# Will this change to a Trainium2 kernel pass its check?

The kernel runs 3 model parts in a row (unet, mamba780, pythia1b) on the 8 cores of one Trainium2 chip. It is written with Tile and Bass and kept as a source tree under src/, which a build step joins into one file. The check builds it, runs it in the instruction-level simulator with the race detector on, and compares the outputs with a reference. The source before the change passes.

## The change

~~~diff
--- a/src/mamba/config.py
+++ b/src/mamba/config.py
@@ -11,5 +11,5 @@
 }
 GA, TV, TP, PARAM_ROWS = 0, 12, 24, 32
 ORDER = (2, 0, 1)
-PG, Z, DT, U, WO, END = 34, 40, 46, 52, 58, 59
+PG, Z, DT, U, WO, END = 32, 38, 44, 50, 56, 57
 
--- a/src/pythia/attn.py
+++ b/src/pythia/attn.py
@@ -56,7 +56,7 @@
     for b in range(24):
         t = FIRST + b
         for e in range(2):
-            pe.matmul(out[:, t : t + 1], m["KT"][:, e, 128 * b : 128 * b + 128], m["qT"][:, e, t : t + 1], start=e == 0, stop=e == 1)
+            pe.matmul(out[:, t : t + 1], m["KT"][:, b, e], m["qT"][:, e, t : t + 1], start=e == 0, stop=e == 1)
     pe.wait_ge(s.dve, dve)
     for e in range(2):
         mm = pe.matmul(kit.ps[6][0:32, 256:257], m["prod"][:, e], m["onesf"][:, 0:1], start=e == 0, stop=e == 1)
--- a/src/pythia/cache.py
+++ b/src/pythia/cache.py
@@ -1,21 +1,21 @@
 from src.pythia.config import K
 def turn(kit, n, groups, banks):
     nc, m, s = kit.nc, kit.m, kit.s
+    flat = m["KT"].rearrange("p b e r -> p (b e r)")
     nc.tensor.wait_ge(s.ring[K % 8], 16 * (K // 8 + 1))
     nc.tensor.wait_ge(s.act, n.act)
     nc.tensor.wait_ge(s.dve, n.dve)
     for i, group in enumerate(groups):
         ps = kit.psb(banks[i % 2])
-        e, j = divmod(8 * group, 24)
         if i >= 2:
             nc.tensor.wait_ge(*((s.dve, n.dve + i // 2) if i % 2 else (s.act, n.act + i // 2)))
         for k in range(8):
-            mm = nc.tensor.transpose(ps[:, 128 * k : 128 * k + 128], m["pK"][:, j + k, 128 * e : 128 * e + 128], m["identb"])
+            b, e = divmod(8 * group + k, 2)
+            mm = nc.tensor.transpose(ps[:, 128 * k : 128 * k + 128], m["pK"][:, b, 128 * e : 128 * e + 128], m["identb"])
         mm.then_inc(s.pe)
         engine = nc.vector if i % 2 else nc.scalar
         engine.wait_ge(s.pe, n.pe + i + 1)
-        out = m["KT"][:, e].rearrange("q (p j) -> q j p", j=24)[:, j : j + 8]
-        ps = ps.rearrange("q (j p) -> q j p", j=8)
+        out = flat[:, 1024 * group : 1024 * group + 1024]
         (nc.vector.tensor_copy(out, ps).then_inc(s.dve) if i % 2 else nc.scalar.copy(out, ps).then_inc(s.act))
     k = len(groups)
     return n._replace(pe=n.pe + k, act=n.act + (k + 1) // 2, dve=n.dve + k // 2)
--- a/src/pythia/config.py
+++ b/src/pythia/config.py
@@ -17,5 +17,5 @@
 }
 PARAMS = (("g_a", 16), ("b_a", 16), ("g_m", 16), ("b_m", 16), ("b_o", 16), ("b_down", 16), ("b_up", 8))
 GA, BA, GM, BM, BO, BD, BU = 0, 16, 32, 48, 64, 80, 96
-K, V, QKV, UP, OUT, DOWN, END = 32, 33, 59, 62, 66, 67, 71
+K, V, QKV, UP, OUT, DOWN, END = 57, 58, 59, 62, 66, 67, 71
 
--- a/src/pythia/plan.py
+++ b/src/pythia/plan.py
@@ -8,7 +8,7 @@
     ("pk", 118912, (128, 16, 256), BF16, U_IN, P_QKV),
     ("pv", 127104, (128, 16, 256), BF16, U_IN, P_QKV),
     ("pup", 135296, (128, 16, 1024), BF16, U_IN, P_FF),
-    ("KT", 15360, (128, 2, 3072), BF16, U_O, P_AT),
+    ("KT", 15360, (128, 24, 2, 128), BF16, U_O, P_AT),
     ("pwo", 86144, (128, 2, 2048), BF16, M_SSD, P_FF),
     ("pdB", 94336, (128, 1, 2048), BF16, M_SSD, P_FF),
     ("pdA", 51200, (128, 2, 2048), BF16, M_SSD, P_FF),
--- a/src/pythia/weights.py
+++ b/src/pythia/weights.py
@@ -2,8 +2,7 @@
 from src.pythia.config import PARAMS, QKV
 def cache(kit, name, at):
     src = kit.ins["pythia1b_" + {"pK": "k_past", "pV": "v_past"}[name]]
-    src = src.rearrange("b one r e -> (b one r) e").rearrange("(p j) e -> p j e", p=128) if name == "pK" else src.rearrange("b one r e -> r (b one) e")
-    return stream.issue(kit, at, [(kit.m[name], src)])
+    return stream.issue(kit, at, [(kit.m[name], src.rearrange("b one r e -> r (b one) e"))])
 def dealt(tensor):
     return tensor.rearrange("(p t) c -> p t c", p=128)
 def first(kit):
--- a/src/schedule.py
+++ b/src/schedule.py
@@ -7,7 +7,7 @@
 from src.pythia import cache, norm
 from src.pythia import plan as pythia_plan
 from src.pythia import weights as pythia_weights
-from src.pythia.config import END, K, OUT, V
+from src.pythia.config import END, OUT, V
 from src.unet import attn, conv, intake, output, weights
 from src.unet import plan as unet_plan
 GRANTS = 8
@@ -15,19 +15,21 @@
 def early_loads(kit):
     recv = kit.s.recv
     weights.convs(kit)
+    stream.hold(kit, recv[2], 64)
     weights.projections(kit)
-    stream.hold(kit, recv[2], 64)
-    pythia_weights.cache(kit, "pK", K)
+    stream.hold(kit, recv[2], 112)
+    at = mamba_weights.run(kit)
+    pythia_weights.cache(kit, "pK", at)
+    stream.hold(kit, recv[5], 48)
     pythia_weights.cache(kit, "pV", V)
-    stream.hold(kit, recv[2], 112)
-    mamba_weights.run(kit)
-    stream.hold(kit, recv[5], 48)
     pythia_weights.first(kit)
 def unet(kit, n):
     n = consts.build(kit, n)
     early_loads(kit)
-    n = intake.run(kit, n, (mamba_weights.params, pythia_weights.parameters))
+    n = intake.run(kit, n)
+    mamba_weights.params(kit)
     n = conv.first(kit, n)
+    pythia_weights.parameters(kit)
     n = conv.second(kit, n)
     n = attn.run(kit, n)
     n = cache.turn(kit, n, range(3), (2, 6))
--- a/src/unet/intake.py
+++ b/src/unet/intake.py
@@ -54,12 +54,10 @@
     g.tensor_copy(m["po"][:, :, 0:1], mine[:, :, bass.ds(core, 1)]).then_inc(s.pool)
     g.tensor_copy(m["po"][:, :, 1:2], mine[:, :, bass.ds(core // 4 + 8, 1)]).then_inc(s.pool)
     return n._replace(pe=n.pe + 1, dve=n.dve + 1, pool=n.pool + 2)
-def run(kit, n, loads):
+def run(kit, n):
     nc, m, s = kit.nc, kit.m, kit.s
     g = nc.gpsimd
     n = own(kit, n)
-    for load in loads:
-        load(kit)
     n = parameters(kit, n)
     nc.tensor.wait_ge(s.pool, consts.GROUPS)
     n = groupnorm.affine(kit, n, m["pc"][:, G1], m["pc"][:, B1], m["aff"][:, 0], kit.ps[7][:, 256:264], EPS, 1)
~~~

## Review

The change reorders weight loads, changes the layout of the key cache and its transposed copy and renumbers stream positions. What does src/schedule.py show of the order of loads, holds and stages around early_loads?

~~~text
$ cat -n src/schedule.py | sed -n '1,80p'
1	from src.common import consts, exchange, pe, stream
2	from src.common.kit import N
3	from src.mamba import block, handover, out, prenorm, proj
4	from src.mamba import plan as mamba_plan
5	from src.mamba import weights as mamba_weights
6	from src.pythia import block as pythia_block
7	from src.pythia import cache, norm
8	from src.pythia import plan as pythia_plan
9	from src.pythia import weights as pythia_weights
10	from src.pythia.config import END, K, OUT, V
11	from src.unet import attn, conv, intake, output, weights
12	from src.unet import plan as unet_plan
13	GRANTS = 8
14	ROWS = [*consts.ROWS, *unet_plan.ROWS, *mamba_plan.ROWS, *pythia_plan.ROWS]
15	def early_loads(kit):
16	    recv = kit.s.recv
17	    weights.convs(kit)
18	    weights.projections(kit)
19	    stream.hold(kit, recv[2], 64)
20	    pythia_weights.cache(kit, "pK", K)
21	    pythia_weights.cache(kit, "pV", V)
22	    stream.hold(kit, recv[2], 112)
23	    mamba_weights.run(kit)
24	    stream.hold(kit, recv[5], 48)
25	    pythia_weights.first(kit)
26	def unet(kit, n):
27	    n = consts.build(kit, n)
28	    early_loads(kit)
29	    n = intake.run(kit, n, (mamba_weights.params, pythia_weights.parameters))
30	    n = conv.first(kit, n)
31	    n = conv.second(kit, n)
32	    n = attn.run(kit, n)
33	    n = cache.turn(kit, n, range(3), (2, 6))
34	    n = output.run(kit, n)
35	    return cache.turn(kit, n, range(3, 6), (2, 6))
36	def settle(kit, n):
37	    g, s = kit.nc.gpsimd, kit.s
38	    for lane, count in ((6, 64), (5, 64), (7, 16), (0, 128)):
39	        g.wait_ge(s.recv[lane], count)
40	    g.wait_ge(s.sent, n.sent)
41	    g.wait_ge(s.gone, 16 * GRANTS)
42	    for i in range(8):
43	        g.wait_ge(s.ring[i], 16 * ((END - 1 - i) // 8 + 1))
44	    g.sem_inc(s.settled, 1)
45	def run(kit):
46	    s, m, done = kit.s, kit.m, {}
47	    with kit.tc.tile_critical(name="all", done=done):
48	        n = unet(kit, N())
49	        turned = n.pe
50	        n = norm.setup(kit, n)
51	        n = prenorm.setup(kit, n)
52	        pe.warm(kit, 1, 20)
53	        n = block.project(kit, n)
54	        stream.hold(kit, s.pe, turned)
55	        at = pythia_weights.rest(kit, "pwo", OUT)
56	        at = pythia_weights.rest(kit, "pdB", at)
57	        for name, group in (("pdA", 8), ("pdC", 17)):
58	            stream.hold(kit, s.pe, n.pe - proj.PE_END + group)
59	            at = pythia_weights.rest(kit, name, at)
60	        n = block.scan(kit, n)
61	        values = n.pool - 4
62	        rows = n
63	        n, qkv = pythia_block.project(kit, n)
64	        stream.hold(kit, s.pe, qkv.pe)
65	        pythia_weights.rest(kit, "pdD", at)
66	        n = pythia_block.attend(kit, n, qkv, values)
67	        settle(kit, n)
68	        done[s.act, rows.act] = [m["y0n"]]
69	        done[s.pool, rows.pool] = [m["y0n"]]
70	        done[s.act, n.act] = done[s.dve, n.dve] = [m["orow"]]
71	        done[s.pool, n.pool] = []
72	        done[s.settled, 1] = [ap for name, ap in m.items() if name not in ("y0n", "orow")] + kit.ps
73	    handover.store(kit)
74	    for b in range(3):
75	        out.store(kit, b)
76	    kit.nc.sync.dma_start(out=kit.outs[2], in_=m["orow"])
~~~

The change renumbers positions in the load stream. Which lines of src/ define or use the stream, its ring semaphores and its hold function?

~~~text
$ grep -rnE 'stream\.|s\.ring|ring\b' src
src/mamba/proj.py:10:        kit.nc.tensor.wait_ge(kit.s.ring[load % 8], 16 * (load // 8 + 1))
src/mamba/weights.py:21:        at = stream.issue(kit, at, by_tiles(dst, src))
src/mamba/weights.py:23:    return stream.issue(kit, at, [(m["mwo"].rearrange("p (r k) c -> p r (k c)", k=3), wo)])
src/mamba/out.py:20:    pe.wait_ge(s.ring[WO % 8], 16 * (WO // 8 + 1))
src/pythia/attn.py:9:        pe.wait_ge(s.ring[load % 8], 16 * (load // 8 + 1))
src/pythia/attn.py:105:    nc.tensor.wait_ge(s.ring[V % 8], 16 * (V // 8 + 1))
src/pythia/weights.py:6:    return stream.issue(kit, at, [(kit.m[name], src)])
src/pythia/weights.py:11:    at = stream.issue(kit, QKV, [(m["p" + n], dealt(ins["pythia1b_w_" + n])) for n in "qkv"])
src/pythia/weights.py:13:    return stream.issue(kit, at, [(m["pup"][:, 4 * i : 4 * i + 4], src[:, 4 * i : 4 * i + 4]) for i in range(4)])
src/pythia/weights.py:17:    src = {"pwo": stream.rows(ins["pythia1b_w_o"]), "pdA": down[:, 0:2], "pdB": down[:, 2:3], "pdC": down[:, 3:5], "pdD": down[:, 5:8]}
src/pythia/weights.py:18:    return stream.issue(kit, at, [(m[name], src[name])])
src/pythia/ffn.py:8:        pe.wait_ge(s.ring[load % 8], 16 * (load // 8 + 1))
src/pythia/ffn.py:43:        pe.wait_ge(s.ring[load % 8], 16 * (load // 8 + 1))
src/pythia/ffn.py:51:    pe.wait_ge(s.ring[OUT % 8], 16 * (OUT // 8 + 1))
src/pythia/cache.py:4:    nc.tensor.wait_ge(s.ring[K % 8], 16 * (K // 8 + 1))
src/schedule.py:19:    stream.hold(kit, recv[2], 64)
src/schedule.py:22:    stream.hold(kit, recv[2], 112)
src/schedule.py:24:    stream.hold(kit, recv[5], 48)
src/schedule.py:43:        g.wait_ge(s.ring[i], 16 * ((END - 1 - i) // 8 + 1))
src/schedule.py:54:        stream.hold(kit, s.pe, turned)
src/schedule.py:58:            stream.hold(kit, s.pe, n.pe - proj.PE_END + group)
src/schedule.py:64:        stream.hold(kit, s.pe, qkv.pe)
src/common/kit.py:19:        self.ring = [tc.alloc_semaphore(f"ring{i}") for i in range(RING)]
src/common/stream.py:5:    q, ring = engine or kit.nc.sync, kit.s.ring
src/common/stream.py:9:            q.wait_ge(ring[i % RING], 16 * (i // RING))
src/common/stream.py:10:        q.dma_start(out=dst, in_=src).then_inc(ring[i % RING], 16)
src/unet/intake.py:13:    nc.tensor.wait_ge(s.ring[X], 16)
src/unet/output.py:11:    pe.wait_ge(s.ring[WO % 8], 16 * (WO // 8 + 1))
src/unet/attn.py:24:            pe.wait_ge(s.ring[load % 8], 16 * (load // 8 + 1))
src/unet/conv.py:54:        pe.wait_ge(s.ring[(load + i) % 8], 16 * ((load + i) // 8 + 1))
src/unet/weights.py:6:    stream.issue(kit, X, [(m["xo"], ins["unet_x"].rearrange("(b p) c -> p b c", p=128))])
src/unet/weights.py:21:    return stream.issue(kit, at, [(d.rearrange("p t c -> p (t c)"), s) for d, s in loads])
src/unet/weights.py:26:        stream.hold(kit, kit.s.recv[lane], 32)
src/unet/weights.py:35:    return stream.issue(kit, at, loads)
src/unet/weights.py:42:    return stream.issue(kit, at, [(kit.m["wo"], src)])
src/build.py:6:module's names by string (globals(), getattr on a module), assignments to another module's names.
~~~

In src/schedule.py, lines 15-25 issue convs, projections, hold, pK, pV, hold, mamba, hold, first; cache.py line 4 waits on position K, and stream.py lines 5-10 issue on nc.sync by default. How does src/common/stream.py number positions and implement hold?

~~~text
$ cat -n src/common/stream.py | sed -n '1,40p'
1	from src.common.kit import RING
2	def hold(kit, sem, value):
3	    kit.nc.sync.wait_ge(sem, value)
4	def issue(kit, first, loads, engine=None):
5	    q, ring = engine or kit.nc.sync, kit.s.ring
6	    loads = list(loads)
7	    for i, (dst, src) in enumerate(loads, first):
8	        if i >= RING:
9	            q.wait_ge(ring[i % RING], 16 * (i // RING))
10	        q.dma_start(out=dst, in_=src).then_inc(ring[i % RING], 16)
11	    return first + len(loads)
12	def rows(tensor):
13	    return tensor.rearrange("(t p) c -> p t c", p=128)
~~~

In stream.py lines 7-10, position i, from RING on, waits on ring[i % RING] at 16*(i // RING) before its own increment by 16; lines 2-3 make hold a wait on nc.sync. Which loads, positions and engines do run and params in src/mamba/weights.py use?

~~~text
$ cat -n src/mamba/weights.py | sed -n '1,45p'
1	from concourse import bass
2	from src.common import stream
3	from src.mamba.config import GA, PG, TP, TV
4	def by_tiles(dst, src):
5	    head = src[0:1280].rearrange("(r x) c -> r x c", x=160)
6	    yield dst[:, 0:8], head[:, 0:128].rearrange("r x c -> x r c")
7	    for a in range(2):
8	        yield dst[:, 8 + a], head[:, 128 + 16 * a : 144 + 16 * a]
9	    yield dst[:, 10], src[1280:1408]
10	    yield dst[0:96, 11], src[1440:1536]
11	    yield dst[96:128, 11], src[1408:1440]
12	def run(kit):
13	    m, ins, core = kit.m, kit.ins, kit.core["sync"]
14	    u, at = ins["mamba780_w_u"], PG
15	    for dst, src in (
16	        (m["mpg"], u[:, 3072:3328]),
17	        (m["mz"][:, :, 0:384], ins["mamba780_w_z"]),
18	        (m["mz"][:, :, 384:390], ins["mamba780_w_dt"][:, bass.ds(core * 6, 6)]),
19	        (m["mu"], u[:, bass.ds(core * 384, 384)]),
20	    ):
21	        at = stream.issue(kit, at, by_tiles(dst, src))
22	    wo = ins["mamba780_w_o"].rearrange("(r p k) c -> p r (k c)", p=128, k=3)
23	    return stream.issue(kit, at, [(m["mwo"].rearrange("p (r k) c -> p r (k c)", k=3), wo)])
24	PARAM_LOADS = 6 + 2 + 4
25	def params(kit):
26	    nc, m, ins = kit.nc, kit.m, kit.ins
27	    core, rows = nc.scalar.partition_id(), m["mrows"]
28	    g, taps = ins["mamba780_g_a"], ins["mamba780_taps"]
29	    head = g[0:1280].rearrange("(r x) -> r x", x=160)
30	    loads = [(rows[GA : GA + 8], head[:, 0:128])]
31	    loads += [(rows[GA + 8 + a : GA + 9 + a], head[:, 128 + 16 * a : 144 + 16 * a].unsqueeze(0)) for a in range(2)]
32	    loads += [(rows[GA + 10 : GA + 11], g[1280:1408].unsqueeze(0))]
33	    loads += [(rows[GA + 11 : GA + 12, 0:96], g[1440:1536].unsqueeze(0)), (rows[GA + 11 : GA + 12, 96:128], g[1408:1440].unsqueeze(0))]
34	    loads += [(rows[TV : TV + 12], taps[:, bass.ds(core * 384, 384)].rearrange("j (t k) -> j t k", k=128))]
35	    loads += [(rows[TP : TP + 8], taps[:, 3072:3328].rearrange("j (t k) -> j t k", k=128))]
36	    loads += [(m["gob"], ins["mamba780_g_o"].rearrange("(p k) -> p k", k=3))]
37	    loads += [(m[dst], ins["mamba780_" + n].partition_broadcast(128)) for dst, n in (("dtb", "dt_bias"), ("alog", "a_log"), ("skp", "skip"))]
38	    for dst, src in loads:
39	        nc.scalar.dma_start(out=dst, in_=src).then_inc(kit.s.par[2], 16)
~~~

by_tiles in src/mamba/weights.py lines 6-11 yields six loads for each of four tensors and line 23 one more, so PG 32 gives 57 for pK. The hazards are pK now behind recv[2] 112, projections behind recv[2] 64, pV behind recv[5] 48, and parameters later. src/mamba/weights.py line 39 increments par[2] from nc.scalar loads, which the change issues later. Which lines of src/ wait on or count the par semaphores?

~~~text
$ grep -rnE 'par\[|PARAM_LOADS|\.par\b' src
src/mamba/weights.py:24:PARAM_LOADS = 6 + 2 + 4
src/mamba/weights.py:39:        nc.scalar.dma_start(out=dst, in_=src).then_inc(kit.s.par[2], 16)
src/mamba/prenorm.py:4:from src.mamba.weights import PARAM_LOADS
src/mamba/prenorm.py:8:    nc.tensor.wait_ge(s.par[2], 16 * PARAM_LOADS)
src/mamba/prenorm.py:12:    nc.scalar.wait_ge(s.par[2], 16 * PARAM_LOADS)
src/mamba/prenorm.py:35:        a.dma_start(out=m["dup"][96 + 16 * i : 112 + 16 * i], in_=x[0:16, 8 + i]).then_inc(s.par[3], 16)
src/mamba/prenorm.py:41:            v.wait_ge(s.par[3], 32)
src/pythia/norm.py:3:from src.pythia.weights import PARAM_LOADS
src/pythia/norm.py:7:    nc.vector.wait_ge(s.par[4], 16 * PARAM_LOADS)
src/pythia/attn.py:3:from src.pythia.weights import PARAM_LOADS
src/pythia/attn.py:10:    pe.wait_ge(s.par[4], 16 * PARAM_LOADS)
src/pythia/weights.py:19:PARAM_LOADS = len(PARAMS) + 5
src/pythia/weights.py:29:        nc.scalar.dma_start(out=dst, in_=src).then_inc(kit.s.par[4], 16)
src/common/kit.py:18:        self.par = [tc.alloc_semaphore(f"par{i}") for i in range(5)]
src/unet/intake.py:35:    nc.tensor.wait_ge(s.par[0], 16 * k)
src/unet/intake.py:47:    nc.tensor.wait_ge(s.par[1], 112)
src/unet/conv.py:52:    pe.wait_ge(s.par[1], 112)
src/unet/weights.py:9:        q.dma_start(out=m["urow"][i : i + 1], in_=row(name)).then_inc(kit.s.par[0], 16)
src/unet/weights.py:11:        q.dma_start(out=m[dst][i : i + 1], in_=row(name)).then_inc(kit.s.par[1], 16)
src/unet/weights.py:14:        q.dma_start(out=m["hrow"][10 * i : 10 * i + 10], in_=vec).then_inc(kit.s.par[1], 16)
~~~

The semaphores par[2] and par[4] are awaited in src/mamba/prenorm.py lines 8 and 12, src/pythia/norm.py line 7 and src/pythia/attn.py line 10. schedule.py lines 19 and 22 hold recv[2] at 64 and 112. In src/unet/conv.py, which sends does each round make, and how many credits do they depend on?

~~~text
$ cat -n src/unet/conv.py | sed -n '40,119p'
40	    nc, m, s = kit.nc, kit.m, kit.s
41	    nc.tensor.matmul(out, m["sel4"], m["rp"], start=True, stop=False)
42	    for b in range(4 if residual else 0):
43	        nc.tensor.matmul(out[:, 128 * b : 128 * b + 128], m["xo"][:, b, 128:160], m["identb"], start=False, stop=False)
44	    bias(kit, out, row, slice(128, 160), 512, start=False, stop=True).then_inc(s.pe)
45	def run(kit, n, rnd, name, load, residual):
46	    nc, m, s = kit.nc, kit.m, kit.s
47	    v, pe, a, g = nc.vector, nc.tensor, nc.scalar, nc.gpsimd
48	    w, row = m[name], m[name.replace("c", "crow")]
49	    (_, cut), _ = share.parts(rnd)
50	    banks = [kit.ps[i] for i in BANKS[rnd - 1]]
51	    p0, p1, rem = banks[0][:, 0:cut], banks[2][:, 0 : 512 - cut], banks[3][0:32]
52	    pe.wait_ge(s.par[1], 112)
53	    for i in range(6):
54	        pe.wait_ge(s.ring[(load + i) % 8], 16 * ((load + i) // 8 + 1))
55	    part(kit, w, row, p0, 0, cut, range(10), residual, n.act - 8).then_inc(s.pe)
56	    rest(kit, w, banks[1], n.act - 4)
57	    part(kit, w, row, p1, cut, 512, range(4), residual)
58	    pe.wait_ge(s.dve, n.dve + 3)
59	    total(kit, row, rem, residual)
60	    part(kit, w, row, p1, cut, 512, range(4, 10), residual).then_inc(s.pe)
61	    pe_warm.warm(kit, IDLE[rnd - 1], 4)
62	    v.wait_ge(s.sent, n.sent)
63	    v.wait_ge(s.pe, n.pe + 1)
64	    v.tensor_copy(m["hs"][:, 0:cut], p0).then_inc(s.dve)
65	    v.bn_stats(m["bn"][:, 0, 0:6], p0).then_inc(s.dve)
66	    v.wait_ge(s.pe, n.pe + 2)
67	    v.tensor_copy(m["rp"], banks[1]).then_inc(s.dve)
68	    v.wait_ge(s.pe, n.pe + 3)
69	    v.tensor_copy(m["hr"], rem).then_inc(s.dve)
70	    v.bn_stats(m["bn"][0:32, 1, 0:6], rem).then_inc(s.dve)
71	    at = groupnorm.moments(kit, n._replace(dve=n.dve + 5), 1, 1).dve
72	    g.wait_ge(s.credit[0], 16 * rnd)
73	    g.wait_ge(s.dve, n.dve + 1)
74	    share.main(kit, rnd, 0)
75	    g.wait_ge(s.dve, n.dve + 4)
76	    share.rem(kit, rnd, 0)
77	    share.rem(kit, rnd, 1)
78	    a.wait_ge(s.sent, n.sent)
79	    a.wait_ge(s.pe, n.pe + 4)
80	    a.copy(m["hs"][:, cut:512], p1).then_inc(s.act)
81	    g.wait_ge(s.act, n.act + 1)
82	    share.main(kit, rnd, 1)
83	    v.wait_ge(s.act, n.act + 1)
84	    v.bn_stats(m["bn"][:, 0, 6:12], m["hs"][:, cut:512]).then_inc(s.dve)
85	    n = groupnorm.moments(kit, n._replace(pe=n.pe + 4, act=n.act + 1, dve=at + 1), 0, 2)
86	    gain, shift = ((G2, B2), (G3, B3))[rnd - 1]
87	    n = groupnorm.affine(kit, n, m["pc"][:, gain], m["pc"][:, shift], m["aff"][:, rnd], banks[4], EPS, IDLE[rnd - 1])
88	    pe_warm.warm(kit, IDLE[rnd - 1], 16)
89	    g.wait_ge(s.dve, n.dve)
90	    share.affine(kit, rnd)
91	    return n._replace(sent=n.sent + (144 if rnd == 2 else 96))
92	def first(kit, n):
93	    n = run(kit, n, 1, "c1", C1, False)
94	    n = share.normalize(kit, n, 1)
95	    n = share.silu(kit, n, 1)
96	    kit.nc.gpsimd.wait_ge(kit.s.dve, n.dve)
97	    exchange.grant(kit, 0, [kit.m["G"]])
98	    return n
99	def second(kit, n):
100	    nc, m, s = kit.nc, kit.m, kit.s
101	    n = run(kit, n, 2, "c2", C2, True)
102	    (_, cut), _ = share.parts(2)
103	    banks = [kit.ps[i] for i in BANKS[1]]
104	    nc.scalar.wait_ge(s.dve, n.dve)
105	    for dst, ps in ((m["x2"][:, 0:cut], banks[0][:, 0:cut]), (m["x2"][:, cut:512], banks[2][:, 0 : 512 - cut]), (m["x2r"], banks[3][0:32])):
106	        nc.scalar.copy(dst, ps).then_inc(s.act)
107	    return share.normalize(kit, n._replace(act=n.act + 3), 2)
~~~

pV now stands behind recv[5] 48. In which order does src/unet/output.py do its waits, matmuls and sends, and what raises recv[5]?

~~~text
$ cat -n src/unet/output.py | sed -n '1,60p'
1	from src.common import exchange
2	from src.common.kit import ALU
3	from src.unet import conv
4	from src.unet.config import WO
5	def project(kit, n):
6	    nc, m, s = kit.nc, kit.m, kit.s
7	    pe, w = nc.tensor, m["wo"]
8	    mine, other = kit.ps[0], kit.ps[3][0:32]
9	    pe.wait_ge(s.recv[2], 128)
10	    pe.wait_ge(s.recv[3], 16)
11	    pe.wait_ge(s.ring[WO % 8], 16 * (WO // 8 + 1))
12	    for t in range(8):
13	        g = slice(32 * (t % 4), 32 * (t % 4) + 32)
14	        mm = pe.matmul(kit.ps[1][g], w[:, t, 128:160], m["Gm"][:, t, 0:512], start=t < 4, stop=t >= 4)
15	    mm.then_inc(s.pe)
16	    nc.scalar.wait_ge(s.pe, n.pe + 1)
17	    nc.scalar.copy(m["rp"], kit.ps[1]).then_inc(s.act)
18	    conv.bias(kit, mine, m["urow_o"], slice(0, 128), 512, start=True, stop=False)
19	    for t in range(8):
20	        pe.matmul(mine, w[:, t, 0:128], m["Gm"][:, t, 0:512], start=False, stop=False)
21	    pe.wait_ge(s.act, n.act + 1)
22	    pe.matmul(other, m["sel4"], m["rp"], start=True, stop=False)
23	    conv.bias(kit, other, m["urow_o"], slice(128, 160), 512, start=False, stop=False)
24	    pe.wait_ge(s.recv[4], 16)
25	    for out, cols in ((mine, slice(0, 128)), (other, slice(128, 160))):
26	        for t in (8, 9):
27	            mm = pe.matmul(out, w[:, t, cols], m["Gm"][:, 4 * t - 32 : 4 * t - 28, 512:640], start=False, stop=t == 9)
28	        mm.then_inc(s.pe)
29	def run(kit, n):
30	    nc, m, s = kit.nc, kit.m, kit.s
31	    v, g = nc.vector, nc.gpsimd
32	    project(kit, n)
33	    v.wait_ge(s.sent, n.sent)
34	    for group, dst, ps, x in (
35	        (2, m["hs"][:, 0:384], kit.ps[0][:, 0:384], m["x2"][:, 0:384]),
36	        (3, m["hr"], kit.ps[3][0:32], m["x2r"]),
37	        (3, m["hs"][:, 384:512], kit.ps[0][:, 384:512], m["x2"][:, 384:512]),
38	    ):
39	        v.wait_ge(s.pe, n.pe + group)
40	        v.tensor_tensor(dst, ps, x, ALU.add).then_inc(s.dve)
41	    g.wait_ge(s.credit[2], 16)
42	    for lane, lo, hi, first in ((5, 0, 384, 1), (6, 384, 512, 3)):
43	        g.wait_ge(s.dve, n.dve + first)
44	        exchange.send(kit, lane, m["G0"][:, 0:8, lo:hi], m["hs"][:, lo:hi])
45	        g.wait_ge(s.dve, n.dve + 2)
46	        exchange.send_rem(kit, lane, m["G0"][:, :, lo:hi], m["hr"][:, lo:hi])
47	    return n._replace(pe=n.pe + 3, act=n.act + 1, dve=n.dve + 3, sent=n.sent + 96)
~~~

The output.py order is waits on recv[2] 128 at line 9, then sends on lanes 5 and 6 at lines 42-46, so recv[5] reaches 48 only after projections are used. Which lanes does src/unet/share.py send on in rounds 0 to 2?

~~~text
$ grep -rnE . src/unet/share.py
1:from src.common import exchange
2:from src.common.kit import ACT, ALU
3:from src.unet.config import SPLIT
4:COUNT = (32, 64, 112)
5:CHUNKS = (0, 2, 4, 7, 10)
6:def parts(rnd):
7:    return (0, SPLIT[rnd]), (SPLIT[rnd], 512)
8:def chunk(t):
9:    return 1 + (t >= 2) + (t >= 4) + (t >= 7)
10:def send_main(kit, rnd, lane, dst, src):
11:    (exchange.send_woven if rnd < 2 else exchange.send)(kit, lane, dst[:, 0:8], src)
12:def send_rem(kit, rnd, lane, dst, src):
13:    if rnd < 2:
14:        exchange.send_woven(kit, lane, dst[:, 8:10], src)
15:    else:
16:        exchange.send_rem(kit, lane, dst, src)
17:def affine(kit, rnd):
18:    aff, dst = kit.m["aff"][:, rnd], kit.m["AF"][:, rnd]
19:    send_main(kit, rnd, 2, dst, aff[:, 0])
20:    send_rem(kit, rnd, 2, dst, aff[0:32, 1])
21:def main(kit, rnd, i):
22:    lo, hi = parts(rnd)[i]
23:    send_main(kit, rnd, i, kit.m["G"][:, :, lo:hi], kit.m["hs"][:, lo:hi])
24:def rem(kit, rnd, i):
25:    lo, hi = parts(rnd)[i]
26:    send_rem(kit, rnd, i, kit.m["G"][:, :, lo:hi], kit.m["hr"][:, lo:hi])
27:def normalize(kit, n, rnd):
28:    v, m, s = kit.nc.vector, kit.m, kit.s
29:    af = m["AF"][:, rnd]
30:    v.wait_ge(s.recv[2], COUNT[rnd])
31:    for i, (lo, hi) in enumerate(parts(rnd)):
32:        v.wait_ge(s.recv[i], COUNT[rnd])
33:        for t in range(10):
34:            v.tensor_scalar(m["hp"][:, t, 2 + lo : 2 + hi], m["G"][:, t, lo:hi], af[:, t, 0:1], af[:, t, 1:2], ALU.mult, ALU.add).then_inc(s.dve)
35:    return n._replace(dve=n.dve + 20)
36:def silu(kit, n, rnd):
37:    a, m, s = kit.nc.scalar, kit.m, kit.s
38:    for i, (lo, hi) in enumerate(parts(rnd)):
39:        for c in range(4):
40:            a.wait_ge(s.dve, n.dve - 20 + 10 * i + CHUNKS[c + 1])
(43 lines in all)
~~~

share.py line 4 puts recv[2] at 32, 64 and 112 after rounds 0 to 2, all before attn, so the holds need no projection weight. The change moves ring positions of the mamba loads to 32 to 56, and src/mamba/proj.py line 10 waits ring[load % 8] for a load that its callers name. Do its lines take PG, Z, DT and U from config with six loads each, so that every new position is awaited?

~~~text
$ cat -n src/mamba/proj.py | sed -n '1,75p'
1	from src.common import exchange
2	from src.common.kit import ACT, ALU
3	from src.mamba import prenorm
4	from src.mamba.config import DT, PG, U, Z
5	PE_END, ACT_END, DVE_END, POOL_END = 22, 26, 32, 3
6	Z_PE, Z_ACT, Z_DVE = {2: 4, 0: 6, 1: 8}, {2: 3, 0: 5, 1: 6}, {2: 2, 0: 4, 1: 5}
7	Z_BANK = {2: 2, 0: 3, 1: 4}
8	def weights(kit, first):
9	    for load in range(first, first + 6):
10	        kit.nc.tensor.wait_ge(kit.s.ring[load % 8], 16 * (load // 8 + 1))
11	def tile(kit, bank, w, lo, xg_at=None):
12	    nc, m, s = kit.nc, kit.m, kit.s
13	    for t in range(12):
14	        if xg_at is not None:
15	            nc.tensor.wait_ge(s.dve, xg_at + t)
16	        mm = nc.tensor.matmul(kit.ps[bank][:, 0:384], w[:, t, lo : lo + 128], m["xg"][:, t], start=t == 0, stop=t == 11)
17	    mm.then_inc(s.pe)
18	def gate(kit, b):
19	    nc, m = kit.nc, kit.m
20	    for t in range(12):
21	        mm = nc.tensor.matmul(kit.ps[Z_BANK[b]][:, 0:390], m["xg"][:, t, 128 * b : 128 * b + 128], m["mz"][:, t, 0:390], start=t == 0, stop=t == 11)
22	    mm.then_inc(kit.s.pe)
23	def conv(kit, bank, k):
24	    nc, m = kit.nc, kit.m
25	    for j in range(4):
26	        mm = nc.tensor.matmul(kit.ps[bank][:, 0:384], m["dg"][:, 4 * k + j], m["up"][:, k, j : j + 384], start=j == 0, stop=j == 3)
27	    mm.then_inc(kit.s.pe)
28	def turn(kit, bank, k, chunks):
29	    nc, m = kit.nc, kit.m
30	    for i, b in enumerate(chunks):
31	        mm = nc.tensor.transpose(kit.psb(bank)[:, 128 * i : 128 * i + 128], m["uS"][:, k, 128 * b : 128 * b + 128], m["identb"])
32	    mm.then_inc(kit.s.pe)
33	def decays(kit, banks, b):
34	    nc, m = kit.nc, kit.m
35	    for i, bank in enumerate(banks):
36	        for h in range(3):
37	            ps = kit.ps[bank][:, 128 * h : 128 * h + 128]
38	            for half in range(2):
39	                col = 6 * b + 3 * i + h
40	                nc.tensor.matmul(ps, m["dAb"][:, half, col : col + 1].to_broadcast([128, 128]), m["trib"], start=half == 0, stop=False)
41	            mm = nc.tensor.matmul(ps, m["identb"], m["fence"], start=False, stop=True)
42	        mm.then_inc(kit.s.pe)
43	def run_pe(kit, n, xg_at):
44	    nc, m, s = kit.nc, kit.m, kit.s
45	    pe = nc.tensor
46	    act, dve = (lambda k: pe.wait_ge(s.act, n.act + k)), (lambda k: pe.wait_ge(s.dve, n.dve + k))
47	    weights(kit, PG)
48	    act(0)
49	    tile(kit, 0, m["mpg"], 0, xg_at)
50	    prenorm.row(kit, n._replace(pe=n.pe + 1))
51	    tile(kit, 1, m["mpg"], 128)
52	    weights(kit, Z)
53	    weights(kit, DT)
54	    gate(kit, 2)
55	    dve(1)
56	    conv(kit, 5, 3)
57	    gate(kit, 0)
58	    dve(3)
59	    act(1)
60	    conv(kit, 6, 4)
61	    gate(kit, 1)
62	    weights(kit, U)
63	    tile(kit, 0, m["mu"], 0)
64	    act(4)
65	    for b in range(3):
66	        part = slice(128 * b, 128 * b + 128)
67	        mm = pe.matmul(kit.ps[7][:, part], m["uS"][:, 3, part], m["uS"][:, 4, part], start=True, stop=True)
68	    mm.then_inc(s.pe)
69	    turn(kit, 5, 3, (0, 1))
70	    tile(kit, 1, m["mu"], 128)
71	    dve(7)
72	    flat = m["dA"].rearrange("p b h -> p (b h)")
73	    pe.matmul(kit.ps[6][:, 0:18], m["tri"], flat, start=True, stop=True)
74	    pe.matmul(kit.ps[6][:, 32:50], m["onesf"][:, 0:1].to_broadcast([128, 128]), flat, start=True, stop=True).then_inc(s.pe)
75	    dve(8)
~~~

proj.py lines 8-10 and 47-62 await six loads each from PG, Z, DT and U, so 32 to 55 are awaited, with WO at 56 in out.py line 20; config lines move PG to 32 in step with issue. Does src/unet/config.py place WK and WO so that projections end at position 31?

~~~text
$ grep -rnE 'WK|WQ|WV|WO|C1|C2|X =|past|END' src/unet/config.py
17:X, C1, C2, WK, WQ, WV, WO, END = 0, 1, 7, 13, 19, 25, 31, 32
~~~

unet/config.py ends at 31. turn waits ring K on the tensor engine and copies with scalar and vector. Which waits stand on the tensor engine between turn's copies and the KT matmuls in pythia/attn.py, and do they cover scalar and vector copies?

~~~text
$ cat -n src/pythia/attn.py | sed -n '1,66p'
1	from src.common.kit import ACT, ALU, AX
2	from src.pythia.config import FIRST, QKV, V
3	from src.pythia.weights import PARAM_LOADS
4	def project(kit, n, ready):
5	    nc, m, s = kit.nc, kit.m, kit.s
6	    v, pe = nc.vector, nc.tensor
7	    outs = (("pq", kit.ps[5][:, 0:256]), ("pk", kit.ps[5][:, 256:512]), ("pv", kit.ps[6][:, 0:256]))
8	    for load in range(QKV, QKV + 3):
9	        pe.wait_ge(s.ring[load % 8], 16 * (load // 8 + 1))
10	    pe.wait_ge(s.par[4], 16 * PARAM_LOADS)
11	    for t in range(16):
12	        pe.wait_ge(s.dve, ready - 15 + t)
13	        g = slice(32 * (t % 4), 32 * (t % 4) + 32)
14	        for i, (w, ps) in enumerate(outs):
15	            if w != "pk":
16	                pe.matmul(ps[g], m["hA"][:, t], m[w][:, t], start=t < 4, stop=False, skip_group_check=True)
17	            else:
18	                pe.matmul(ps[g], m["hA"][:, t], m[w][:, t], start=False, stop=False, skip_group_check=True)
19	    for i, (w, ps) in enumerate(outs):
20	        row = m["brow"][:, 256 * i : 256 * i + 256]
21	        mm = pe.matmul(ps[0:32], m["ones"][0:1, 0:32], row, start=False, stop=True, skip_group_check=True)
22	    mm.then_inc(s.pe)
23	    qk = kit.ps[5].rearrange("p (i e) -> p i e", i=2)
24	    lo, hi = qk[:, :, 0:32], qk[:, :, 32:64]
25	    cos, sin = (m["cs"][:, i : i + 1].to_broadcast([128, 2, 32]) for i in range(2))
26	    v.wait_ge(s.pe, n.pe + 1)
27	    for i, (a, b) in enumerate(((lo, cos), (hi, sin), (hi, cos), (lo, sin))):
28	        v.tensor_tensor(m["rt"][:, i], a, b, ALU.mult).then_inc(s.dve)
29	    v.tensor_copy(m["qkvp"][:, 0:2, 64:256], qk[:, :, 64:256]).then_inc(s.dve)
30	    v.wait_ge(s.dve, n.dve + 4)
31	    v.tensor_tensor(m["qkvp"][:, 0:2, 0:32], m["rt"][:, 0], m["rt"][:, 1], ALU.subtract).then_inc(s.dve)
32	    v.tensor_tensor(m["qkvp"][:, 0:2, 32:64], m["rt"][:, 2], m["rt"][:, 3], ALU.add).then_inc(s.dve)
33	    nc.scalar.wait_ge(s.pe, n.pe + 1)
34	    nc.scalar.copy(m["qkvp"][:, 2], kit.ps[6][:, 0:256]).then_inc(s.act)
35	    return n._replace(pe=n.pe + 1, act=n.act + 1, dve=n.dve + 7)
36	def combine(kit, n, act, dve):
37	    nc, m, s = kit.nc, kit.m, kit.s
38	    v = nc.vector
39	    flat, ps = m["qkvp"].rearrange("p k e -> p (k e)"), kit.ps[4][:, 0:192]
40	    nc.tensor.wait_ge(s.act, act)
41	    nc.tensor.wait_ge(s.dve, dve)
42	    for i in range(6):
43	        mm = nc.tensor.matmul(ps[:, 32 * i : 32 * i + 32], flat[:, 128 * i : 128 * i + 128], m["sel4b"], start=True, stop=True)
44	    mm.then_inc(s.pe)
45	    v.wait_ge(s.pe, n.pe + 1)
46	    v.tensor_copy(m["qT"], ps[:, 0:64].rearrange("p (e t) -> p e t", e=2)).then_inc(s.dve)
47	    v.tensor_copy(m["qkvT"].rearrange("p k t -> p (k t)"), ps).then_inc(s.dve)
48	    v.memset(m["s32"], 0.0).then_inc(s.dve)
49	    v.wait_ge(s.dve, n.dve + 2)
50	    v.tensor_tensor(m["prod"], m["qkvT"][:, 0:2], m["qkvT"][:, 2:4], ALU.mult).then_inc(s.dve)
51	    return n._replace(pe=n.pe + 1, dve=n.dve + 4)
52	def scores(kit, n, dve):
53	    nc, m, s = kit.nc, kit.m, kit.s
54	    pe, out = nc.tensor, kit.ps[5][:, 0:32]
55	    pe.wait_ge(s.dve, dve - 3)
56	    for b in range(24):
57	        t = FIRST + b
58	        for e in range(2):
59	            pe.matmul(out[:, t : t + 1], m["KT"][:, e, 128 * b : 128 * b + 128], m["qT"][:, e, t : t + 1], start=e == 0, stop=e == 1)
60	    pe.wait_ge(s.dve, dve)
61	    for e in range(2):
62	        mm = pe.matmul(kit.ps[6][0:32, 256:257], m["prod"][:, e], m["onesf"][:, 0:1], start=e == 0, stop=e == 1)
63	    mm.then_inc(s.pe)
64	    return n._replace(pe=n.pe + 1)
65	def turn(kit, n):
66	    nc, m, s = kit.nc, kit.m, kit.s
~~~

pythia/attn.py lines 40-59 show PE waits on act and dve before the KT matmuls, and lines 52-55 pass dve - 3. In src/pythia/block.py, do the callers pass counts at or above those after the second turn?

~~~text
$ grep -rnE . src/pythia/block.py
1:from src.mamba import out, ssd
2:from src.pythia import attn, ffn, final, norm
3:def project(kit, n):
4:    ready = n.dve + 24
5:    n = norm.run(kit, n)
6:    n = attn.project(kit, n, ready)
7:    return ffn.up(kit, n, ready + 16), n
8:def attend(kit, n, qkv, values):
9:    up = n
10:    n = attn.combine(kit, n, qkv.act, qkv.dve)
11:    combined = n.dve
12:    n = ssd.chunk(kit, n, 2, values)
13:    n = attn.scores(kit, n, combined)
14:    n = attn.turn(kit, n)
15:    n = ffn.hidden(kit, n, up.act, up.dve)
16:    hid = n.act - 1
17:    n = attn.softmax(kit, n)
18:    n = out.run(kit, n, 0, 0)
19:    ffn.down(kit, hid)
20:    n = attn.weighted(kit, n)
21:    n = attn.values(kit, n, n.dve)
22:    mixed = n.dve
23:    n = out.run(kit, n, 1, 0)
24:    n = ffn.attended(kit, n, mixed)
25:    return final.run(kit, n)
~~~

In block.py, lines 8-13 pass project counts, taken after both turns, to combine ahead of the KT matmuls. The detector's rule for a late wait was not shown, so the held counts remain lightly open. Does the changed kernel pass the check?

## Verdict

1. The change delays the U-Net projections, pK, pV and parameter loads, lays pK out like pV and stores KT by block.
2. Cycle risk, weighed most: turn now needs pK behind recv[2] 112. share.py line 4 and normalize line 30 reach 32, 64 and 112 before attn; output.py line 9 wants 128 later. The hold at 64 needs no projection weight. pK stands ahead of the recv[5] 48 hold, which output.py fills after turn; nc.tensor waits for pV by name at pythia/attn.py line 105, and later waits on ring[2] (stream.py line 9 for position 66, ffn.py line 51, schedule.py line 43) take it in too. No cycle appears.
3. Ring: unet/config.py ends at 31; four times six mamba loads from 32 and one at 56 give K 57, V 58, QKV 59. Issue order equals numbering, and proj.py lines 8-10 follow the constants.
4. Memory: KT keeps 6144 elements per partition; groups 0-2 fill the first half as before. The mamba loads move up two positions, ahead of pK and pV but still behind the recv[2] hold at 112; the projections, pK, pV and the parameter loads move later.
5. KT values: flat offset 128*(2b+e) matches KT[:, b, e]; column r is past row 128b+r, as before. Group writers and counts are unchanged, and combine waits on act and dve before scores.
6. Parameters: prenorm.py lines 8 and 12, norm.py line 7 and attn.py line 10 still wait for full par counts.
7. Open but light: the detector's treatment of a hold met late; the same thresholds and credits stood before. The kernel likely passes.

Forecast: passes.

## The check

~~~text
tile_stack_unet_mamba780_pythia1b.py: 36 modules, 1820 lines
Relative error of output 0 in the simulator: 3.719e-03
Relative error of output 1 in the simulator: 5.310e-03
Relative error of output 2 in the simulator: 6.105e-03
1 passed
~~~

## What the pass rests on

The check passed, with relative errors of 3.719e-03, 5.310e-03 and 6.105e-03. The chosen order is pK ahead of the recv[5] hold in early_loads. Does swapping these two lines leave the tensor engine waiting on ring[1] and the sync queue on recv[5]?

The order in early_loads of src/schedule.py issues pK before nc.sync waits for recv[5] at 48. The first cache.turn stands ahead of output.run, and nc.tensor waits there for pK at position 57, which is ring[1] at 128. The sends on lane 5 at output.py lines 42-46 need the output matmuls that follow that turn on nc.tensor. With pK behind the hold, nc.sync waits for the lane 5 sends, those sends wait for nc.tensor, and nc.tensor waits for pK, on every core.

~~~diff
--- a/src/schedule.py
+++ b/src/schedule.py
@@ -19,8 +19,8 @@
     weights.projections(kit)
     stream.hold(kit, recv[2], 112)
     at = mamba_weights.run(kit)
+    stream.hold(kit, recv[5], 48)
     pythia_weights.cache(kit, "pK", at)
-    stream.hold(kit, recv[5], 48)
     pythia_weights.cache(kit, "pV", V)
     pythia_weights.first(kit)
 def unet(kit, n):
~~~

The likely result is a deadlock of the run in the simulator: the tensor engine should wait for ring1 at 128 in the first turn, and the sync queue should wait for recv5 at 48, which no core sends.

~~~text
tile_stack_unet_mamba780_pythia1b.py: 36 modules, 1820 lines
E   concourse.bass_interp.DeadlockException: Deadlock detected!
Core 5 deadlocked waiting for Sem126 (recv5), sem=0 is_ge 48 in I-399
Core 5 deadlocked waiting for Sem101 (pe_at), sem=49 is_ge 51 in I-1446
Core 5 deadlocked waiting for Sem111 (ring1), sem=112 is_ge 128 in I-1426
Core 5 deadlocked waiting for Sem101 (pe_at), sem=49 is_ge 50 in I-1436
Core 5 deadlocked waiting for Sem103 (dve_at), sem=155 is_ge 157 in I-1497
(cores stuck: [0, 1, 2, 3, 4, 5, 6, 7]; every core's waits and its program are in check.log)
1 failed
~~~

## Why

In the changed early_loads of src/schedule.py, nc.sync issues pK at position 57 after the recv[2] hold at 112 and before the recv[5] hold at 48. share.py gives 112 as the round 2 count on recv[2], which normalize awaits before attn. The first cache.turn can therefore get pK on ring[1] at 128, and output.run, whose matmuls stand behind that turn on nc.tensor, can send on lane 5. Swapping pK with the recv[5] hold deadlocked all eight cores: on core 5, recv5 stood at 0 of 48 and ring1 at 112 of 128. The runs isolate this order, but not the KT layout, the renumbering or the later parameter loads, which passed together. In these runs, the kernel held with pK issued ahead of the recv[5] hold, and it deadlocked with pK behind it.

Read before the verdict: src/schedule.py:1-80, src/common/stream.py:1-40, src/mamba/weights.py:1-45, src/unet/conv.py:40-119, src/unet/output.py:1-60, src/mamba/proj.py:1-75, src/pythia/attn.py:1-66.
